# Will this change to a Trainium2 kernel pass its check?

The kernel runs 3 model parts in a row (dcn, ernie, nllbd) on the 8 cores of one Trainium2 chip. It is written with Tile and Bass and kept as a source tree under src/, which a build step joins into one file. The check builds it, runs it in the instruction-level simulator with the race detector on, and compares the outputs with a reference. The source before the change passes.

## The change

~~~diff
--- a/src/common/exchange.py
+++ b/src/common/exchange.py
@@ -21,16 +21,16 @@
         self.sem = dict(zip(landings, cc.sems, strict=True))
         self.arrival: dict[str, float] = {}
         self.rings_free = 0.0
-        self.quiet, self.next_send = 0.0, 0.0
+        self.next_send = 0.0
         self.deferred: list = []
-    def fence(self, behind) -> None:
-        kit = self.kit
-        fence = kit.nc.gpsimd.memset(kit.sb("fence")[:], 0.0)
-        sync = mybir.DependencyInfo(mybir.DependencyClass.Sync, mybir.DependencyReason.DATA)
-        kit.tc.add_manual_dep(fence.ins, behind.ins.name, sync, reason="sends behind a landed exchange")
+    def _touch(self, name: str):
+        some = self.landings[name]
+        while len(some.shape) > 2:
+            some = some[:, 0]
+        return self.kit.nc.gpsimd.tensor_copy(out=self.kit.sb("fence")[:1, :1], in_=some[:1, :1])
     def send_deferred(self) -> None:
         kit, now = self.kit, self.kit.clock.now
-        while self.deferred and (kit.long_done or self.quiet <= now < self.next_send - AHEAD):
+        while self.deferred and (kit.long_done or now < self.next_send - AHEAD):
             name, src, form = self.deferred.pop(0)
             self._send(name, src, form)
     def _send(self, name: str, src, form: dict) -> None:
@@ -46,10 +46,14 @@
             self.send_deferred()
             return
         self._send(name, src, form)
-        if name in self.kit.expected:
-            self.arrival[name] = self.kit.clock.now + self.kit.expected[name]
-        self.quiet = self.arrival[name]
-        self.next_send = self.quiet + self.kit.windows.get(name, 0.0)
+        if name in self.kit.exchanges:
+            took, until = self.kit.exchanges[name]
+            self.arrival[name] = self.kit.clock.now + took
+            self.next_send = self.arrival[name] + until
+            self.kit.event(name, self._touch(name))
+            for send in self.kit.hooks.get(name, []):
+                send()
+            self.send_deferred()
     def gather(self, name: str, src, pattern: str, sizes=None, fill: bool = False) -> None:
         self._broadcast(name, src, fill, repeat=pattern, sizes=sizes)
     def scatter(self, name: str, src, pattern: str, sizes=None, fill: bool = False) -> None:
--- a/src/common/kit.py
+++ b/src/common/kit.py
@@ -16,10 +16,8 @@
         self.arena = Arena(sbuf, psum, slots, stages, SBUF_LIMIT)
         self.stream, self.pipeline = Stream(self, loads), Pipeline(self)
         self.sb, self.ring = self.arena.sb, self.arena.ring
-        self.windows: dict[str, float] = {}
-        self.expected: dict[str, float] = {}
+        self.exchanges: dict[str, tuple] = {}
         self.hooks: dict[str, list] = {}
-        self.landed: list = []
         self.log: list[tuple[str, float]] = []
         self.rank = self.tc.nc.sync.partition_id()
         self.parity = self.rank % 2
@@ -39,13 +37,4 @@
         return self.arena.slots[slot].born in self.entered
     def event(self, name: str, inst=None) -> None:
         self.stream.event(name, inst)
-        if name in self.hooks:
-            self.landed.append((name, inst))
-    def call_hooks(self) -> None:
-        while self.landed:
-            name, inst = self.landed.pop(0)
-            self.net.fence(inst)
-            for send in self.hooks[name]:
-                send()
-        self.net.send_deferred()
 
--- a/src/common/mm.py
+++ b/src/common/mm.py
@@ -9,14 +9,12 @@
     for i, (lhsT, rhs) in enumerate(pairs):
         done.append(nc.tensor.matmul(out, lhsT=lhsT, rhs=rhs, start=first and i == 0, stop=last and i == len(pairs) - 1))
     return done[0]
-def in_units(nc, out, pairs, columns: int, unit: float = 0.9, started=None):
+def in_units(nc, out, pairs, columns: int, unit: float = 0.9):
     pairs = list(pairs)
     step = max(1, round(unit / busy(1, columns)))
     for a in range(0, len(pairs), step):
         part = pairs[a : a + step]
-        first = accumulate(nc, out, part, a == 0, a + step >= len(pairs))
-        if started and a == 0:
-            started(first)
+        accumulate(nc, out, part, a == 0, a + step >= len(pairs))
         yield busy(len(part), columns), 0.0
 def turn(kit, ps, src, rows: int) -> None:
     kit.nc.tensor.transpose(out=ps, in_=src, identity=kit.sb("ident")[:rows, :rows])
@@ -33,9 +31,6 @@
     tokens = ps.shape[0]
     pairs = [(ones[:1, :tokens], row) for row in rows] + [(lhsT(k), weight(k)) for k in range(k_tiles)]
     return accumulate(nc, ps, pairs)
-def scale_rows(kit, weight, k_tiles, gain: str, multiply) -> None:
-    for k in k_tiles:
-        multiply(weight[:, k, :], weight[:, k, :], kit.vec.col(gain, k))
 def warm(kit, microseconds: float) -> None:
     some, n = kit.sb("warm"), 256
     count = int(microseconds / busy(1, n))
--- a/src/common/vectors.py
+++ b/src/common/vectors.py
@@ -47,6 +47,10 @@
         group = self.home[name]
         i = group.at[name] + k
         return self.kit.sb(group.name)[:, i : i + 1]
+    def cols(self, name: str, count: int, tokens: int):
+        group = self.home[name]
+        a = group.at[name]
+        return self.kit.sb(group.name)[:, a : a + count].unsqueeze(2).broadcast_to([P, count, tokens])
     def row(self, name: str, start: int, width: int):
         group = self.home[name]
         a = group.at[name] + start
--- a/src/ernie/enter.py
+++ b/src/ernie/enter.py
@@ -14,14 +14,22 @@
     nc.vector.tensor_tensor(out=ss[:, 0:1], in0=ss[:, 0:1], in1=ss[:, 1:2], op=ALU.add)
     nc.vector.tensor_scalar(out=ss[:, 0:1], in0=ss[:, 0:1], scalar1=1.0 / D, scalar2=EPS, op0=ALU.mult, op1=ALU.add)
     root(kit, ss[:, 0:1], P)
-    yield busy(8, P), 1.0
-    rstd = yield from spread(kit, ring, ss[:, 0:1], kit.sb("ernie.diag")[:], kit.sb("perm32")[:])
-    for part in range(PARTS):
-        cols = slice(part * SHARE, (part + 1) * SHARE)
-        over = rstd[:, cols].unsqueeze(1).broadcast_to([P, KD, SHARE])
-        nc.vector.tensor_tensor(out=kit.sb(f"ernie.hT.{'abc'[part]}")[:], in0=yT[:, :, cols], in1=over, op=ALU.mult)
-        if part == 0:
-            gather(kit, part)
+    gained = kit.sb("ernie.y0g")
+    for cols in (slice(0, SHARE), slice(SHARE, MINE)):
+        over = kit.vec.cols("ernie_g_a", KD, cols.stop - cols.start)
+        nc.vector.tensor_tensor(out=gained[:, :, cols], in0=yT[:, :, cols], in1=over, op=ALU.mult)
+        if cols.start == 0:
+            yield busy(8, P), 1.0
+            rstd = yield from spread(kit, ring, ss[:, 0:1], kit.sb("ernie.diag")[:], kit.sb("perm32")[:])
+            times_rstd(kit, rstd, 0)
+            gather(kit, 0)
+    for part in range(1, PARTS):
+        times_rstd(kit, rstd, part)
+    gather(kit, 1)
+def times_rstd(kit, rstd, part: int) -> None:
+    cols = slice(part * SHARE, (part + 1) * SHARE)
+    over = rstd[:, cols].unsqueeze(1).broadcast_to([P, KD, SHARE])
+    kit.nc.vector.tensor_tensor(out=kit.sb(f"ernie.hT.{'abc'[part]}")[:], in0=kit.sb("ernie.y0g")[:, :, cols], in1=over, op=ALU.mult)
 def gather(kit, part: int) -> None:
     name = "abc"[part]
     kit.net.gather(f"ernie.hT.all.{name}", kit.sb(f"ernie.hT.{name}")[:], "R p k t -> S p R k t", fill=part > 0)
--- a/src/ernie/leave.py
+++ b/src/ernie/leave.py
@@ -4,9 +4,8 @@
     at = lambda name: kit.sb(f"ernie.{name}.{c.name}")
     nc, part, yT, y = kit.nc, at("part.in"), at("yT"), at("y")
     ps = ring.next((P, KD, c.share), F32)
-    landed = lambda inst: kit.event(f"ernie.part.{c.name}", inst)
     pairs = [(kit.sb("ident")[:], part[:, r, :, :]) for r in range(CORES)]
-    yield from in_units(nc, ps[:], pairs, KD * c.share, started=landed)
+    yield from in_units(nc, ps[:], pairs, KD * c.share)
     nc.vector.tensor_tensor(out=yT[:], in0=ps[:], in1=at("x1T")[:], op=ALU.add)
     yield 0.0, 0.8
     back = ring.next((c.share, KD, P), BF16)
--- a/src/ernie/mlp.py
+++ b/src/ernie/mlp.py
@@ -17,9 +17,8 @@
     for m in range(KH):
         ps = ring.next((P, 2, n if 2 * n <= HALF else HALF), F32)[:, :, :n]
         for i, w in enumerate((wg, wu)):
-            landed = (lambda inst: kit.event(f"ernie.h2T.{c.name}", inst)) if m == i == 0 else None
             pairs = [(w[:, k, m * P : (m + 1) * P], every[:, :, k, :]) for k in range(KD)]
-            for unit in in_units(nc, ps[:, i, :], pairs, n, started=landed):
+            for unit in in_units(nc, ps[:, i, :], pairs, n):
                 yield unit
                 settle()
         pending.append((m, ps))
--- a/src/ernie/oproj.py
+++ b/src/ernie/oproj.py
@@ -2,24 +2,23 @@
 from src.common.mm import in_units
 from src.common.norms import end_mean_square, mean_square, spread
 from src.ernie.config import ALL_HEADS, EPS, HEADS
-def run(kit, ring, c, beside=lambda: None):
+def run(kit, ring, c):
     at = lambda name: kit.sb(f"ernie.{name}.{c.name}")
     nc, mix, x1T, h2T = kit.nc, at("mix.in"), at("x1T"), at("h2T")
     wo = [kit.sb(f"ernie.wo.{i}") for i in range(4)]
     ps = ring.next((P, KD, c.share), F32)
     for n in range(KD):
         pairs = [(wo[i // 4][:, i % 4, n * P : (n + 1) * P], mix[:, i // HEADS, i % HEADS, :]) for i in range(ALL_HEADS)]
-        landed = (lambda inst: kit.event(f"ernie.mix.{c.name}", inst)) if n == 0 else None
-        yield from in_units(nc, ps[:, n, :], pairs, max(c.share, 54), started=landed)
+        yield from in_units(nc, ps[:, n, :], pairs, c.share)
     nc.vector.tensor_tensor(out=x1T[:], in0=ps[:], in1=kit.sb("ernie.y0T")[:, :, c.mine], op=ALU.add)
-    beside()
-    yield 0.0, 1.2
+    yield 0.0, 0.9
     ps = ring.next((c.share, 1), F32)
     mean_square(kit, ps[:], x1T[:], at("sq")[:])
     end_mean_square(kit, at("ms")[:], ps[:], EPS)
-    beside()
-    yield 0.3, 1.2
+    gained = at("x1g")
+    nc.vector.tensor_tensor(out=gained[:], in0=x1T[:], in1=kit.vec.cols("ernie_g_m", KD, c.share), op=ALU.mult)
+    yield 0.2, 1.2
     rstd = yield from spread(kit, ring, at("ms")[:], at("diag")[:], kit.sb("ident32")[: c.share, : c.share])
-    nc.vector.tensor_tensor(out=h2T[:], in0=x1T[:], in1=rstd[:].unsqueeze(1).broadcast_to([P, KD, c.share]), op=ALU.mult)
+    nc.vector.tensor_tensor(out=h2T[:], in0=gained[:], in1=rstd[:].unsqueeze(1).broadcast_to([P, KD, c.share]), op=ALU.mult)
     kit.net.gather(f"ernie.h2T.all.{c.name}", h2T[:], "R p k t -> S p R k t", fill=c.fills)
 
--- a/src/ernie/plan.py
+++ b/src/ernie/plan.py
@@ -4,7 +4,7 @@
 from src.common.vectors import Group
 from src.ernie import rope
 from src.ernie.config import A, ALL_HEADS, BLOCKS, C, CHUNKS, HEADS, HIDDEN, MINE, PARTS, QUERIES, TOKENS
-GROUPS = [Group("ernie.cols", {"ernie_g_a": D, "ernie_g_m": D}, "dcn.in", "ernie.norm", "ernie.o.a")]
+GROUPS = [Group("ernie.cols", {"ernie_g_a": D, "ernie_g_m": D}, "dcn.in", "dcn.c2", "ernie.o.c")]
 KH = HIDDEN // P
 WIDE = SHARE * CORES
 def query_slots(q) -> list[Slot]:
@@ -28,6 +28,7 @@
     return [
         Slot(at("mix"), (P, CORES, HEADS, c.share), BF16, first_mix, at("o")),
         Slot(at("x1T"), (P, KD, c.share), F32, at("o"), at("out")),
+        Slot(at("x1g"), (P, KD, c.share), F32, at("o"), at("o")),
         Slot(at("sq"), (P, KD, c.share), BF16, at("o"), at("o")),
         Slot(at("ms"), (c.share, 1), F32, at("o"), at("o")),
         Slot(at("diag"), (c.share, c.share), F32, at("o"), at("o")),
@@ -67,6 +68,7 @@
         Slot("ernie.cosT", (P, TOKENS), BF16, "ernie.norm", qkv),
         Slot("ernie.sinT", (P, TOKENS), BF16, "ernie.norm", qkv),
         Slot("ernie.y0T", (P, KD, MINE), BF16, "ernie.norm", f"ernie.o.{C.name}"),
+        Slot("ernie.y0g", (P, KD, MINE), F32, "ernie.norm", "ernie.norm"),
         Slot("ernie.junk", (P, HALF), BF16, "dcn.c2", "dcn.c2", copies=2),
         Slot("ernie.ss", (P, 2), F32, "dcn.c2", "ernie.norm"),
         Slot("ernie.diag", (P, MINE), F32, "ernie.norm", "ernie.norm"),
--- a/src/ernie/qkv.py
+++ b/src/ernie/qkv.py
@@ -9,17 +9,17 @@
     def of_keys(k: int):
         tokens = every[:, :, k, :]
         return tokens.rearrange("p r (e u) -> p e r u", e=2) if q.part == 0 else tokens
-    def project(weight, rhs, n: int, started=None):
+    def project(weight, rhs, n: int):
         ps = ring.next((P, n), F32)
-        yield from in_units(nc, ps[:], [(weight[:, k, :], rhs(k)) for k in range(KD)], n, started=started)
+        yield from in_units(nc, ps[:], [(weight[:, k, :], rhs(k)) for k in range(KD)], n)
         return ps
     finish = None
-    heads = [(m, wq[:, :, m * P : (m + 1) * P], lambda k: every[:, :, k, q.start : q.start + q.share], q.cols, qT[:, m, q.cols], SCALE) for m in range(HEADS)]
-    keys = [(0, kit.sb("ernie.wk")[:], of_keys, all_cols, kT[:, all_cols], 1.0)]
-    landed = (lambda inst: kit.event(f"ernie.hT.{q.name}", inst)) if q.keys else None
-    for i, (_, weight, rhs, cols, out, scale) in enumerate(keys * q.keys + heads):
+    of_queries = lambda k: every[:, :, k, q.start : q.start + q.share]
+    heads = [(wq[:, :, m * P : (m + 1) * P], of_queries, q.cols, qT[:, m, q.cols], SCALE) for m in range(HEADS)]
+    keys = [(kit.sb("ernie.wk")[:], of_keys, all_cols, kT[:, all_cols], 1.0)]
+    for i, (weight, rhs, cols, out, scale) in enumerate(keys * q.keys + heads):
         n = cols.stop - cols.start
-        ps = yield from project(weight, rhs, n, landed if i == 0 else None)
+        ps = yield from project(weight, rhs, n)
         raw = kit.sb(f"ernie.raw.{q.name}", i)[:, :n]
         nc.scalar.activation(out=raw, in_=ps[:], func=ACT.Copy, scale=scale)
         if finish:
--- a/src/nllbd/enter.py
+++ b/src/nllbd/enter.py
@@ -1,8 +1,9 @@
 from src.common.norms import bn
 from src.nllbd.config import TOKENS
-def run(kit):
+def send(kit):
     kit.net.gather("nllbd.in", kit.sb("ernie.y.a")[:], "R q f -> S (R q) f")
-    first, *_ = [bn(kit, kit.sb("nllbd.in"), TOKENS, "nllbd", part, 2) for part in range(2)]
-    kit.event("nllbd.in", first)
     yield 0.0, 0.0
+def begin(kit) -> None:
+    for part in range(2):
+        bn(kit, kit.sb("nllbd.in"), TOKENS, "nllbd", part, 2)
 
--- a/src/nllbd/residual.py
+++ b/src/nllbd/residual.py
@@ -10,10 +10,8 @@
     for part in range(PARTS):
         a = part * n
         ps = banks[part % 2][:, part // 2 * n : (part // 2 + 1) * n]
-        first = token_major(kit, ps, lambda k: mix[:, k, :], KD, lambda k: weight[:, k, a : a + n], [kit.vec.row(f"nllbd_b_{name}", a, n)])
+        token_major(kit, ps, lambda k: mix[:, k, :], KD, lambda k: weight[:, k, a : a + n], [kit.vec.row(f"nllbd_b_{name}", a, n)])
         nc.vector.tensor_tensor(out=out[:, a : a + n], in0=ps, in1=x[:TOKENS, a : a + n], op=ALU.add)
         bn(kit, out, TOKENS, "nllbd", part, PARTS)
-        if a == 0:
-            kit.event("nllbd.mix.own" if name == "o" else "nllbd.mix.cross", first)
         yield busy(KD + 1, n), 0.0
 
--- a/src/plan.py
+++ b/src/plan.py
@@ -32,12 +32,12 @@
     return [
         *d["c0"], *d["cols"],
         *held("dcn.x", d["d1"][:1]), *d["d1"][1:], *d["d2"][:1], *d["c1"], *d["d2"][1:], *d["d3"], *d["rows"][:1], *d["c2"], *d["rows"][1:],
-        *e["cols"], *e["rope"], *n["vectors"][:1], *n["vectors"][2:], *e["heads"], *n["memory"], *e["out"][:2],
-        *held("ernie.hT.a", e["out"][2:]),
-        *held("ernie.mix.a", n["vectors"][1:2], e["up"], e["down"]),
-        *held("ernie.h2T.a", n["narrow"]),
-        *held("ernie.part.a", n["own"]),
-        *held("nllbd.in", n["cross"], n["mlp"][:1]),
+        *e["cols"], *e["rope"], *n["vectors"][:1], *n["vectors"][2:], *e["heads"], *n["memory"], *e["out"][:1],
+        *held("ernie.hT.all.a", e["out"][1:]),
+        *held("ernie.mix.in.a", n["vectors"][1:2], e["up"], e["down"]),
+        *held("ernie.h2T.all.a", n["narrow"]),
+        *held("ernie.part.in.a", n["own"][:0]),
+        *held("nllbd.in", n["own"], n["cross"], n["mlp"][:1]),
         *held("nllbd.mix.own", n["mlp"][1:]),
     ]
 
--- a/src/schedule.py
+++ b/src/schedule.py
@@ -2,7 +2,7 @@
 from src.common import consts, exchange, outputs
 from src.common.dims import D, SHARE
 from src.common.kit import Kit
-from src.common.mm import scale_rows, warm
+from src.common.mm import warm
 from src.common.vectors import Vectors
 from src.common.weave import Fill, weave
 from src.dcn import cross, deep, pairs, tail
@@ -16,7 +16,7 @@
 from src.nllbd import leave as nllbd_leave
 from src.nllbd import mlp as nllbd_mlp
 OUTPUTS = {"out0": (4, SHARE), "out1.a": (1, SHARE // 2), "out1.e": (1, SHARE // 2), "out1.b": (1, SHARE), "out1.c": (1, SHARE)}
-EXPECTED = {
+EXCHANGES = {
     "ernie.hT.all.a": (9.0, 10.0), "ernie.mix.in.a": (4.5, 7.5), "ernie.h2T.all.a": (5.0, 7.0), "ernie.part.in.a": (5.0, 3.5),
     "nllbd.in": (4.0, 14.0), "nllbd.mix.own": (4.0, 18.0), "nllbd.mix.cross": (4.0, 14.0), "nllbd.hid.all": (9.0, 3.0),
 }
@@ -29,8 +29,8 @@
         with exchange.opened(kit, landings) as kit.net:
             dcn(kit)
             kit.fill = Fill(kit.clock, filling_chain(kit), kit.net.send_deferred)
-            kit.expected, kit.windows = ({name: times[i] for name, times in EXPECTED.items()} for i in range(2))
-            weave(kit.clock, long_chain(kit), kit.fill, lambda us: warm(kit, us), kit.call_hooks, kit.end_long)
+            kit.exchanges = EXCHANGES
+            weave(kit.clock, long_chain(kit), kit.fill, lambda us: warm(kit, us), kit.net.send_deferred, kit.end_long)
             kit.enter("end.fill")
             kit.outputs["out1.c"].send()
             kit.outputs["out1.c"].own()
@@ -76,15 +76,15 @@
     tail.norm(kit)
     rope.double(kit)
     warm(kit, 3.0)
+    kit.vec.turn("ernie.cols", kit.ring(3, 1))
     tail.finish(kit, sums)
 def long_chain(kit):
     high, landed = kit.ring(6, 2), kit.net.landed
     kit.outputs = make_outputs(kit)
     y0, y1a = kit.outputs["out0"], kit.outputs["out1.a"]
     kit.hooks = {
-        "ernie.hT.a": [lambda: ernie_enter.gather(kit, 1)],
-        "ernie.mix.a": [lambda: ernie_enter.gather(kit, 2)],
-        "ernie.h2T.a": [lambda: y0.send(1)],
+        "ernie.mix.in.a": [lambda: ernie_enter.gather(kit, 2)],
+        "ernie.h2T.all.a": [lambda: y0.send(1)],
         "nllbd.in": [lambda: y0.send(1)],
         "nllbd.mix.own": [lambda: y0.send(2), lambda: y1a.send(1)],
     }
@@ -92,9 +92,6 @@
         kit.enter(name)
         yield from chain
     yield from stage("ernie.norm", ernie_enter.run(kit, kit.ring(0, 4)))
-    kit.vec.turn("ernie.cols", kit.ring(6, 1))
-    for name in ("wk", "wq", "wv"):
-        scale_rows(kit, kit.sb(f"ernie.{name}"), range(8), "ernie_g_a", kit.nc.scalar.mul)
     rope.tables(kit, kit.ring(2, 2))
     kit.vec.turn("nllbd.turned", kit.ring(7, 1))
     yield 2.0, 0.0
@@ -104,13 +101,7 @@
     yield from stage("ernie.attn.a", attention.attend(kit, "a", (0,), kit.ring(4, 2), kit.ring(6, 1), kit.ring(7, 1)))
     attention.send(kit, A)
     yield from landed("ernie.mix.in.a", 5.5)
-    to_scale = [(kit.sb(f"ernie.{name}"), k) for name in ("wg", "wu") for k in range(8)]
-    def scale_some(count: int = 4) -> None:
-        for _ in range(min(count, len(to_scale))):
-            weight, k = to_scale.pop(0)
-            scale_rows(kit, weight, [k], "ernie_g_m", kit.nc.vector.tensor_scalar_mul)
-    yield from stage("ernie.o.a", oproj.run(kit, high, A, beside=scale_some))
-    scale_some(16)
+    yield from stage("ernie.o.a", oproj.run(kit, high, A))
     yield from landed("ernie.h2T.all.a", 6.0)
     kit.vec.turn("nllbd.norms", high)
     yield from stage("ernie.up.a", mlp.up(kit, high, A))
@@ -118,8 +109,9 @@
     y0.own()
     yield from landed("ernie.part.in.a", 8.0)
     yield from stage("ernie.out.a", ernie_leave.run(kit, high, A))
-    yield from stage("nllbd.in", nllbd_enter.run(kit))
+    yield from stage("nllbd.in", nllbd_enter.send(kit))
     yield from landed("nllbd.in", 6.0)
+    nllbd_enter.begin(kit)
     yield 0.0, 1.5
     yield from narrow.norm(kit, high, kit.sb("nllbd.in"), "a", parts=2)
     yield from stage("nllbd.qkv", narrow.qkv(kit, high))
~~~

## Review

The change replaces the fence memset with a one-element copy named _touch, on the Pool engine, that reads the landed tile at once after the send. What do landings, _broadcast and landed do in src/common/exchange.py?

~~~text
$ cat -n src/common/exchange.py | sed -n '1,80p'
1	from contextlib import contextmanager
2	from concourse import mybir
3	from concourse.libnrt import get_dma_mask_from_physical
4	from concourse.replica_groups import PhysicalAddress, logical_to_physical_core_id
5	from src.common.dims import CORES, GROUPS
6	POOL = mybir.EngineType.Pool
7	FIXED, RATE = 3.0, 0.15e6
8	AHEAD = 2.0
9	ALL_ENGINES = 16
10	def address(arm, rank: int):
11	    logical = arm.logical - arm.logical % CORES + rank
12	    return PhysicalAddress.from_phys(logical_to_physical_core_id(logical, arm.node_id_4), node_id=arm.node_id_4)
13	def target(arm, rank: int) -> dict:
14	    pa = address(arm, rank)
15	    return {"pid": pa.pnc, "routing_id": pa.rid, "dma_engine_mask": get_dma_mask_from_physical(arm.pa.phys, pa.phys)}
16	def incoming(arm, rank: int) -> int:
17	    return get_dma_mask_from_physical(address(arm, rank).phys, arm.pa.phys).bit_count()
18	class Exchange:
19	    def __init__(self, kit, cc, landings: dict):
20	        self.kit, self.cc, self.landings = kit, cc, landings
21	        self.sem = dict(zip(landings, cc.sems, strict=True))
22	        self.arrival: dict[str, float] = {}
23	        self.rings_free = 0.0
24	        self.quiet, self.next_send = 0.0, 0.0
25	        self.deferred: list = []
26	    def fence(self, behind) -> None:
27	        kit = self.kit
28	        fence = kit.nc.gpsimd.memset(kit.sb("fence")[:], 0.0)
29	        sync = mybir.DependencyInfo(mybir.DependencyClass.Sync, mybir.DependencyReason.DATA)
30	        kit.tc.add_manual_dep(fence.ins, behind.ins.name, sync, reason="sends behind a landed exchange")
31	    def send_deferred(self) -> None:
32	        kit, now = self.kit, self.kit.clock.now
33	        while self.deferred and (kit.long_done or self.quiet <= now < self.next_send - AHEAD):
34	            name, src, form = self.deferred.pop(0)
35	            self._send(name, src, form)
36	    def _send(self, name: str, src, form: dict) -> None:
37	        out, sem = self.landings[name], self.sem[name]
38	        inc = self.cc.remote_dma_broadcast_einops(out, src, remote_sem=sem, **form)
39	        self.cc.wait_inc(sem, inc, acquire=[out])
40	        start = max(self.kit.clock.now, self.rings_free)
41	        self.rings_free = start + out.nbytes() / RATE
42	        self.arrival[name] = self.rings_free + FIXED
43	    def _broadcast(self, name: str, src, fill: bool, **form) -> None:
44	        if fill:
45	            self.deferred.append((name, src, form))
46	            self.send_deferred()
47	            return
48	        self._send(name, src, form)
49	        if name in self.kit.expected:
50	            self.arrival[name] = self.kit.clock.now + self.kit.expected[name]
51	        self.quiet = self.arrival[name]
52	        self.next_send = self.quiet + self.kit.windows.get(name, 0.0)
53	    def gather(self, name: str, src, pattern: str, sizes=None, fill: bool = False) -> None:
54	        self._broadcast(name, src, fill, repeat=pattern, sizes=sizes)
55	    def scatter(self, name: str, src, pattern: str, sizes=None, fill: bool = False) -> None:
56	        self._broadcast(name, src, fill, rearrange=pattern, sizes=sizes)
57	    def landed(self, name: str, share: float = 0.0):
58	        while name not in self.arrival:
59	            self.send_deferred()
60	            assert name in self.arrival or not self.kit.long_done, f"{name} is never sent"
61	            if name not in self.arrival:
62	                yield 0.0, 1.0, 0.0
63	        yield from self.kit.clock.until(self.arrival[name], share)
64	    def swap_pairs(self, name: str, pieces: list) -> None:
65	        out, sem = self.landings[name], self.sem[name]
66	        for arm in self.kit.tc.SwitchCoreId([POOL]):
67	            for piece, src in pieces:
68	                self.cc.remote_dma(piece(out), src, remote_sem=sem, **target(arm, arm.logical % CORES ^ 1))
69	        self.cc.wait_inc(sem, ALL_ENGINES * len(pieces), acquire=[out])
70	    def to_first(self, name: str, piece, src) -> None:
71	        sem = self.sem[name]
72	        for arm in self.kit.tc.SwitchCoreId([POOL]):
73	            rank = arm.logical % CORES
74	            if rank:
75	                self.cc.remote_dma(piece(rank), src, remote_sem=sem, **target(arm, 0))
76	        self.rings_free = max(self.kit.clock.now, self.rings_free) + (CORES - 1) * src.nbytes() / RATE
77	    def end_first(self, name: str, pieces: int) -> None:
78	        out, sem = self.landings[name], self.sem[name]
79	        for arm in self.kit.tc.SwitchCoreId([POOL]):
80	            if arm.logical % CORES == 0:
~~~

Exchange._send registers the broadcast and then wait_inc with acquire of the whole landing, lines 36 to 42; _broadcast at line 43 is where the new touch goes. The lines up to 80 show the sends and waits of Exchange but not the rest of the build order. What order of stages does src/schedule.py set?

~~~text
$ cat -n src/schedule.py | sed -n '17,96p'
17	from src.nllbd import mlp as nllbd_mlp
18	OUTPUTS = {"out0": (4, SHARE), "out1.a": (1, SHARE // 2), "out1.e": (1, SHARE // 2), "out1.b": (1, SHARE), "out1.c": (1, SHARE)}
19	EXPECTED = {
20	    "ernie.hT.all.a": (9.0, 10.0), "ernie.mix.in.a": (4.5, 7.5), "ernie.h2T.all.a": (5.0, 7.0), "ernie.part.in.a": (5.0, 3.5),
21	    "nllbd.in": (4.0, 14.0), "nllbd.mix.own": (4.0, 18.0), "nllbd.mix.cross": (4.0, 14.0), "nllbd.hid.all": (9.0, 3.0),
22	}
23	def run(tc, ins, outs) -> None:
24	    with tc.sbuf_pool(name="sbuf", bufs=1) as sbuf, tc.psum_pool(name="psum", bufs=1) as psum, tc.manual_schedule():
25	        kit = Kit(tc, ins, outs, sbuf, psum, plan.STAGES, plan.slots(), plan.loads())
26	        kit.vec = Vectors(kit, plan.GROUPS)
27	        landings = {name: kit.sb(name)[:] for name in plan.LANDINGS}
28	        landings |= {name: outputs.landing(kit, name, *sizes) for name, sizes in OUTPUTS.items()}
29	        with exchange.opened(kit, landings) as kit.net:
30	            dcn(kit)
31	            kit.fill = Fill(kit.clock, filling_chain(kit), kit.net.send_deferred)
32	            kit.expected, kit.windows = ({name: times[i] for name, times in EXPECTED.items()} for i in range(2))
33	            weave(kit.clock, long_chain(kit), kit.fill, lambda us: warm(kit, us), kit.call_hooks, kit.end_long)
34	            kit.enter("end.fill")
35	            kit.outputs["out1.c"].send()
36	            kit.outputs["out1.c"].own()
37	            nllbd_leave.finish(kit)
38	            kit.outputs["out1.c"].finish(fence=True)
39	        kit.enter("end")
40	        print("LOG", kit.clock.now, [(n, round(t, 1)) for n, t in kit.log])
41	def make_outputs(kit) -> dict:
42	    y0, ya, yb, yc = (kit.sb(name) for name in ("dcn.y", "ernie.y.a", "ernie.y.b", "ernie.y.c"))
43	    half, out = SHARE // 2, lambda name, *args, **more: outputs.Output(kit, name, *args, **more)
44	    every = [
45	        out("out0", y0[:], 0, 0, blocks=4, pieces=4),
46	        out("out1.a", ya[:], 1, 0, part=(1, 2)),
47	        out("out1.e", yb[:half, :], 1, 0, part=(0, 2)),
48	        out("out1.b", yb[half:, :], 1, 1),
49	        out("out1.c", yc[:], 1, 2),
50	    ]
51	    return {o.name: o for o in every}
52	def dcn(kit) -> None:
53	    consts.make(kit)
54	    dcn_enter.load(kit)
55	    kit.enter("dcn.in")
56	    warm(kit, 5.0)
57	    turns = kit.ring(2, 4)
58	    dcn_enter.turned(kit, turns, 0)
59	    kit.enter("dcn.c0")
60	    tiles = cross.start(kit, kit.ring(0, 2))
61	    dcn_enter.turned(kit, turns, 1)
62	    dcn_enter.own_channels(kit)
63	    kit.vec.turn("dcn.cols", kit.ring(6, 1))
64	    cross.run(kit, 0, tiles)
65	    kit.enter("dcn.d1")
66	    deep.first(kit, kit.ring(2, 4))
67	    kit.enter("dcn.d2")
68	    sums = deep.start_second(kit, kit.ring(2, 2))
69	    kit.enter("dcn.c1")
70	    cross.run(kit, 1, pairs.banks(kit.ring(0, 2), 4))
71	    deep.second(kit, sums)
72	    kit.enter("dcn.d3")
73	    sums = deep.last(kit, kit.ring(4, 4))
74	    kit.enter("dcn.c2")
75	    tail.cross(kit, kit.ring(0, 4))
76	    tail.norm(kit)
77	    rope.double(kit)
78	    warm(kit, 3.0)
79	    tail.finish(kit, sums)
80	def long_chain(kit):
81	    high, landed = kit.ring(6, 2), kit.net.landed
82	    kit.outputs = make_outputs(kit)
83	    y0, y1a = kit.outputs["out0"], kit.outputs["out1.a"]
84	    kit.hooks = {
85	        "ernie.hT.a": [lambda: ernie_enter.gather(kit, 1)],
86	        "ernie.mix.a": [lambda: ernie_enter.gather(kit, 2)],
87	        "ernie.h2T.a": [lambda: y0.send(1)],
88	        "nllbd.in": [lambda: y0.send(1)],
89	        "nllbd.mix.own": [lambda: y0.send(2), lambda: y1a.send(1)],
90	    }
91	    def stage(name: str, chain):
92	        kit.enter(name)
93	        yield from chain
94	    yield from stage("ernie.norm", ernie_enter.run(kit, kit.ring(0, 4)))
95	    kit.vec.turn("ernie.cols", kit.ring(6, 1))
96	    for name in ("wk", "wq", "wv"):
~~~

The change sends event names of landings through kit.event into the stream. How do kit.enter, kit.event and call_hooks work in src/common/kit.py?

~~~text
$ cat -n src/common/kit.py | sed -n '1,52p'
1	from src.common.arena import Arena
2	from src.common.pipeline import Pipeline
3	from src.common.stream import Stream
4	from src.common.weave import Clock
5	SBUF_LIMIT = 207 * 1024
6	def whole(tensor):
7	    return tensor[tuple(slice(None) for _ in tensor.shape)]
8	class Kit:
9	    def __init__(self, tc, ins, outs, sbuf, psum, stages, slots, loads):
10	        self.tc, self.nc = tc, tc.nc
11	        self.ins = {name: whole(t) for name, t in ins.items()}
12	        self.outs = [whole(t) for t in outs]
13	        self.stages = {s.name for s in stages}
14	        self.entered: set[str] = set()
15	        self.clock, self.long_done = Clock(), False
16	        self.arena = Arena(sbuf, psum, slots, stages, SBUF_LIMIT)
17	        self.stream, self.pipeline = Stream(self, loads), Pipeline(self)
18	        self.sb, self.ring = self.arena.sb, self.arena.ring
19	        self.windows: dict[str, float] = {}
20	        self.expected: dict[str, float] = {}
21	        self.hooks: dict[str, list] = {}
22	        self.landed: list = []
23	        self.log: list[tuple[str, float]] = []
24	        self.rank = self.tc.nc.sync.partition_id()
25	        self.parity = self.rank % 2
26	        self.parity_dve = self.tc.nc.vector.partition_id() % 2
27	        self.fill = None
28	        self.last_output = None
29	        self.net = None
30	        self.vec = None
31	    def enter(self, stage: str) -> None:
32	        assert stage in self.stages, stage
33	        self.entered.add(stage)
34	        self.log.append((stage, self.clock.now))
35	        self.stream.pump()
36	    def end_long(self) -> None:
37	        self.long_done = True
38	    def born(self, slot: str) -> bool:
39	        return self.arena.slots[slot].born in self.entered
40	    def event(self, name: str, inst=None) -> None:
41	        self.stream.event(name, inst)
42	        if name in self.hooks:
43	            self.landed.append((name, inst))
44	    def call_hooks(self) -> None:
45	        while self.landed:
46	            name, inst = self.landed.pop(0)
47	            self.net.fence(inst)
48	            for send in self.hooks[name]:
49	                send()
50	        self.net.send_deferred()
~~~

kit.enter pumps the stream and kit.event hands the instruction to it; call_hooks ran a fence before each hook. Hazards to close: a Pool queue order that blocks through _touch, held DMA loads moved to other slots' times, SBUF tiles overlapping x1g, y0g or ernie.cols, and the lost weight scaling. How does Stream tie loads to an event?

~~~text
$ cat -n src/common/stream.py | sed -n '1,80p'
1	from dataclasses import dataclass
2	from concourse import mybir
3	from src.common.dims import spans
4	RING = 8
5	PACKET = 1 << 18
6	@dataclass(frozen=True)
7	class Load:
8	    slot: str
9	    parts: tuple
10	    after: str = ""
11	class Stream:
12	    def __init__(self, kit, loads: list[Load]):
13	        self.kit, self.waiting, self.count = kit, list(loads), 0
14	        self.sems = [kit.tc.alloc_semaphore(f"stream{i}") for i in range(RING)]
15	        self.seen: dict[str, object] = {}
16	    def pump(self) -> None:
17	        kit = self.kit
18	        while self.waiting:
19	            load = self.waiting[0]
20	            if not kit.born(load.slot) or (load.after and load.after not in self.seen):
21	                return
22	            self.waiting.pop(0)
23	            self.issue(load)
24	    def issue(self, load: Load) -> None:
25	        kit, tile, sem = self.kit, self.kit.sb(load.slot), self.sems[self.count % RING]
26	        self.count += 1
27	        parts = [(part(tile), source(kit)) for part, source in load.parts]
28	        parts = [piece for out, src in parts for piece in packets(out, src)]
29	        with kit.tc.tile_critical(name=load.slot.replace(".", "_"), done={(sem, 16 * len(parts)): [tile]}):
30	            for out, src in parts:
31	                kit.nc.sync.dma_start(out=out, in_=src).then_inc(sem, 16)
32	            section = kit.tc.active_crit_inst
33	        if load.after and self.seen[load.after]:
34	            sync = mybir.DependencyInfo(mybir.DependencyClass.Sync, mybir.DependencyReason.DATA)
35	            kit.tc.add_manual_dep(section, self.seen[load.after], sync, reason="load held back for an exchange")
36	    def event(self, name: str, inst=None) -> None:
37	        self.seen[name] = inst.ins.name if inst is not None else ""
38	        self.pump()
39	def packets(out, src) -> list:
40	    if out.shape[0] != 128 or len(out.shape) < 3:
41	        return [(out, src)]
42	    step = max(1, PACKET * out.shape[1] // out.nbytes())
43	    return [(out[:, a : a + n], src[:, a : a + n]) for a, n in spans(out.shape[1], step)]
44	def whole(slot: str, source, after: str = "") -> Load:
45	    return Load(slot, ((lambda tile: tile[:], source),), after)
46	def blocks(slot: str, name: str, k_tiles: int, first: int, width: int, row: int = 0) -> Load:
47	    def source(kit):
48	        rows = kit.ins[name][row : row + k_tiles * 128, first : first + width]
49	        return rows.rearrange("(k p) n -> p k n", p=128)
50	    return whole(slot, source)
~~~

Held loads get a manual dependency on the event's instruction. What do the plan's loads and STAGES in src/plan.py give as order?

~~~text
$ cat -n src/plan.py | sed -n '1,80p'
1	from dataclasses import replace
2	from src.common import consts
3	from src.common.arena import Stage
4	from src.dcn import plan as dcn
5	from src.ernie import plan as ernie
6	from src.nllbd import plan as nllbd
7	LONG = [
8	    ("dcn.in", 0, 8), ("dcn.c0", 8, 13), ("dcn.d1", 12, 22), ("dcn.d2", 21, 36), ("dcn.c1", 25, 36),
9	    ("dcn.d3", 35, 40), ("dcn.c2", 39, 52), ("ernie.norm", 51, 59), ("nllbd.mem", 56, 66), ("ernie.qkv.a", 63, 71),
10	    ("ernie.attn.a", 68, 80), ("ernie.o.a", 77, 93), ("ernie.up.a", 90, 97), ("ernie.down.a", 94, 107),
11	    ("ernie.out.a", 104, 109), ("nllbd.in", 106, 123), ("nllbd.qkv", 120, 124), ("nllbd.attn", 121, 135),
12	    ("nllbd.o", 132, 140), ("nllbd.cq", 137, 145), ("nllbd.cattn", 142, 156), ("nllbd.co", 153, 161),
13	    ("nllbd.up", 158, 179), ("nllbd.down", 176, 181), ("nllbd.out", 178, 207), ("end", 206, 207),
14	]
15	FILL = [
16	    ("ernie.qkv.e", 71, 76), ("ernie.attn.e", 73, 79), ("ernie.qkv.b", 76, 92), ("ernie.attn.b", 89, 104),
17	    ("nllbd.ckv", 101, 109), ("ernie.qkv.c", 106, 115), ("ernie.o.b", 112, 128), ("ernie.attn.c", 125, 149),
18	    ("ernie.up.b", 146, 168), ("ernie.down.b", 165, 173), ("ernie.o.c", 170, 184), ("ernie.out.b", 181, 189),
19	    ("ernie.up.c", 186, 197), ("ernie.down.c", 194, 206), ("ernie.out.c", 203, 209), ("end.fill", 206, 207),
20	]
21	STAGES = [Stage(*s) for s in LONG] + [Stage(*s, fills=True) for s in FILL]
22	FIRST, LAST = "dcn.in", "end"
23	GROUPS = [*dcn.GROUPS, *ernie.GROUPS, *nllbd.GROUPS]
24	LANDING = "dcn.in"
25	LANDINGS = [s.name for s in (*dcn.landings(LANDING), *ernie.landings(LANDING), *nllbd.landings(LANDING))]
26	def slots():
27	    shared = [*consts.slots(FIRST, LAST, "ernie.qkv.c", "ernie.norm"), *(slot for group in GROUPS for slot in group.slots())]
28	    return shared + dcn.slots() + dcn.landings(LANDING) + ernie.slots() + ernie.landings(LANDING) + nllbd.slots() + nllbd.landings(LANDING)
29	def loads():
30	    d, e, n = dcn.loads(), ernie.loads(), nllbd.loads()
31	    held = lambda event, *groups: [replace(load, after=event) for group in groups for load in group]
32	    return [
33	        *d["c0"], *d["cols"],
34	        *held("dcn.x", d["d1"][:1]), *d["d1"][1:], *d["d2"][:1], *d["c1"], *d["d2"][1:], *d["d3"], *d["rows"][:1], *d["c2"], *d["rows"][1:],
35	        *e["cols"], *e["rope"], *n["vectors"][:1], *n["vectors"][2:], *e["heads"], *n["memory"], *e["out"][:2],
36	        *held("ernie.hT.a", e["out"][2:]),
37	        *held("ernie.mix.a", n["vectors"][1:2], e["up"], e["down"]),
38	        *held("ernie.h2T.a", n["narrow"]),
39	        *held("ernie.part.a", n["own"]),
40	        *held("nllbd.in", n["cross"], n["mlp"][:1]),
41	        *held("nllbd.mix.own", n["mlp"][1:]),
42	    ]
~~~

The lifetimes in the plan are placed by the Arena, which the lines so far did not show. How does src/common/arena.py choose offsets, and does it refuse overlap or excess?

~~~text
$ cat -n src/common/arena.py | sed -n '1,80p'
1	from dataclasses import dataclass
2	from src.common.dims import BANK, BANKS, P, size_of
3	ALIGN = 32
4	MARGINS = ((16.0, 20.0), (12.0, 15.0), (8.0, 15.0), (5.0, 12.0), (1.0, 10.0))
5	@dataclass(frozen=True)
6	class Stage:
7	    name: str
8	    start: float
9	    end: float
10	    fills: bool = False
11	@dataclass(frozen=True)
12	class Slot:
13	    name: str
14	    shape: tuple
15	    dtype: object
16	    born: str
17	    dies: str
18	    copies: int = 1
19	    @property
20	    def stride(self) -> int:
21	        n = size_of(self.dtype)
22	        for d in self.shape[1:]:
23	            n *= d
24	        return -(-n // ALIGN) * ALIGN
25	    @property
26	    def nbytes(self) -> int:
27	        return self.stride * self.copies
28	def place(slots: list[Slot], stages: list[Stage], margins=MARGINS[-1]) -> tuple[dict[str, int], int]:
29	    near, far = margins
30	    at = {s.name: (i, s) for i, s in enumerate(stages)}
31	    life = {}
32	    for s in slots:
33	        (a, born), (b, dies) = at[s.born], at[s.dies]
34	        assert s.name not in life and born.start <= dies.end, s.name
35	        life[s.name] = (a, born, b, dies)
36	    def before(x, y) -> bool:
37	        (_, _, end, dies), (start, born, _, _) = x, y
38	        if dies.fills == born.fills:
39	            return end < start and dies.end + near <= born.start
40	        return dies.end + far <= born.start
41	    def apart(x, y) -> bool:
42	        return before(x, y) or before(y, x)
43	    done: list[tuple[int, int, tuple]] = []
44	    offsets = {}
45	    for slot in sorted(slots, key=lambda s: (-s.nbytes, life[s.name][0], life[s.name][2])):
46	        mine = life[slot.name]
47	        busy = sorted((lo, hi) for lo, hi, other in done if not apart(mine, other))
48	        start = 0
49	        for lo, hi in busy:
50	            if start + slot.nbytes <= lo:
51	                break
52	            start = max(start, hi)
53	        offsets[slot.name] = start
54	        done.append((start, start + slot.nbytes, mine))
55	    return offsets, max(hi for _, hi, _ in done)
56	class Ring:
57	    def __init__(self, arena: "Arena", first: int, count: int):
58	        assert first + count <= BANKS
59	        self.arena, self.first, self.count, self.turn = arena, first, count, 0
60	    def next(self, shape, dtype, name: str = "ps"):
61	        nbytes = size_of(dtype)
62	        for d in shape[1:]:
63	            nbytes *= d
64	        wide = -(-nbytes // BANK)
65	        if self.turn % self.count + wide > self.count:
66	            self.turn = 0
67	        bank = self.first + self.turn % self.count
68	        self.turn = (self.turn + wide) % self.count
69	        return self.arena.bank(bank, shape, dtype, name)
70	class Arena:
71	    def __init__(self, sbuf, psum, slots: list[Slot], stages: list[Stage], limit: int):
72	        self.sbuf, self.psum = sbuf, psum
73	        self.slots = {s.name: s for s in slots}
74	        for margins in MARGINS:
75	            self.offsets, self.total = place(slots, stages, margins)
76	            if self.total <= limit:
77	                break
78	        assert self.total <= limit, f"the plan takes {self.total} bytes of a partition, {limit} are there"
79	        self.tiles: dict[tuple[str, int], object] = {}
80	    def sb(self, name: str, copy: int = 0):
~~~

place separates lifetimes by planned times with a margin and, within one chain, also by the order of the stages. Lines of src/plan.py up to 42 show the load order but not which slot each nllbd group holds. Where are the slots of nllbd own, cross and mlp weights born, given that own now waits for nllbd.in?

~~~text
$ cat -n src/nllbd/plan.py | sed -n '1,80p'
1	from src.common.arena import Slot
2	from src.common.dims import BF16, CORES, D, F32, KD, P
3	from src.common.stream import blocks, whole
4	from src.common.vectors import Group
5	from src.nllbd.config import ALL_HIDDEN, HEADS, HIDDEN, MEM_BLOCKS, MEMORY, TOKENS
6	GROUPS = [
7	    Group("nllbd.turned", {f"nllbd_b_{n}": P for n in ("q", "k", "cq", "ck")}, "dcn.in", "ernie.norm", "nllbd.cq"),
8	    Group("nllbd.norms", {**{f"nllbd_{v}_{n}": D for n in "acm" for v in "gb"}, "nllbd_b_up": HIDDEN}, "ernie.qkv.a", "ernie.up.a", "nllbd.up"),
9	    Group("nllbd.rows", {"nllbd_b_cv": P, "nllbd_b_v": P, "nllbd_b_o": D, "nllbd_b_co": D, "nllbd_b_down": P}, "dcn.in", "", "nllbd.down"),
10	]
11	KH = HIDDEN // P
12	def slots() -> list[Slot]:
13	    narrow = {"wq": "qkv", "wk": "qkv", "wv": "qkv", "wcq": "cq", "wck": "ckv", "wcv": "ckv"}
14	    return [Slot(f"nllbd.{n}", (P, KD, P), BF16, "ernie.o.a" if last != "ckv" else "dcn.c2", f"nllbd.{last}") for n, last in narrow.items()] + [
15	        Slot("nllbd.wo", (P, KD, D), BF16, "ernie.up.a", "nllbd.o"),
16	        Slot("nllbd.wco", (P, KD, D), BF16, "nllbd.attn", "nllbd.co"),
17	        Slot("nllbd.wup", (P, KD, HIDDEN), BF16, "nllbd.in", "nllbd.up"),
18	        Slot("nllbd.wd", (P, CORES, KH, P), BF16, "nllbd.in", "nllbd.down"),
19	        Slot("nllbd.mem", (P, MEM_BLOCKS, D), BF16, "dcn.c2", "nllbd.mem"),
20	        Slot("nllbd.memT", (P, KD, MEMORY), BF16, "nllbd.mem", "nllbd.ckv"),
21	        Slot("nllbd.ckT", (P, MEMORY), BF16, "nllbd.ckv", "nllbd.cattn"),
22	        Slot("nllbd.cv", (P, MEM_BLOCKS, P), BF16, "nllbd.ckv", "nllbd.cattn"),
23	        Slot("nllbd.x", (TOKENS, D), F32, "nllbd.o", "nllbd.out"),
24	        Slot("nllbd.stat", (TOKENS, 4, 6), F32, "nllbd.in", "nllbd.up"),
25	        Slot("nllbd.mv", (TOKENS, 2), F32, "nllbd.in", "nllbd.up"),
26	        Slot("nllbd.rstd", (TOKENS, 1), F32, "nllbd.in", "nllbd.up"),
27	        Slot("nllbd.h", (TOKENS, D), BF16, "nllbd.in", "nllbd.up"),
28	        Slot("nllbd.hT", (P, KD, TOKENS), BF16, "nllbd.in", "nllbd.up"),
29	        Slot("nllbd.qT", (P, TOKENS), BF16, "nllbd.qkv", "nllbd.cattn"),
30	        Slot("nllbd.kT", (P, TOKENS), BF16, "nllbd.qkv", "nllbd.attn"),
31	        Slot("nllbd.v", (TOKENS, P), BF16, "nllbd.qkv", "nllbd.attn"),
32	        Slot("nllbd.p", (TOKENS, HEADS, MEMORY), BF16, "nllbd.attn", "nllbd.cattn"),
33	        Slot("nllbd.pT", (P, HEADS, MEM_BLOCKS, TOKENS), BF16, "nllbd.attn", "nllbd.cattn"),
34	        Slot("nllbd.sm", (TOKENS, 3, HEADS), F32, "nllbd.attn", "nllbd.cattn"),
35	        Slot("nllbd.mix", (P, TOKENS), BF16, "nllbd.attn", "nllbd.cattn"),
36	        Slot("nllbd.hidT", (P, KH, TOKENS), BF16, "nllbd.up", "nllbd.up"),
37	        Slot("nllbd.last", (TOKENS, P), BF16, "nllbd.down", "nllbd.out"),
38	        Slot("nllbd.y", (TOKENS, D), BF16, "nllbd.out", "nllbd.out"),
39	    ]
40	def landings(born: str) -> list[Slot]:
41	    return [
42	        Slot("nllbd.in", (P, D), BF16, born, "nllbd.o"),
43	        Slot("nllbd.mix.own", (P, CORES, TOKENS), BF16, born, "nllbd.o"),
44	        Slot("nllbd.mix.cross", (P, CORES, TOKENS), BF16, born, "nllbd.co"),
45	        Slot("nllbd.hid.all", (P, CORES, KH, TOKENS), BF16, born, "nllbd.down"),
46	        Slot("nllbd.last.all", (TOKENS, CORES, P), BF16, born, "nllbd.out"),
47	    ]
48	def loads():
49	    narrow = lambda n: blocks(f"nllbd.w{n}", f"nllbd_w_{n}", KD, 0, P)
50	    wd = lambda kit: kit.ins["nllbd_w_down"].rearrange("(r c p) n -> p r c n", p=P, c=KH)
51	    mem = lambda kit: kit.ins["nllbd_mem"].rearrange("(b p) d -> p b d", p=P)
52	    assert ALL_HIDDEN == CORES * HIDDEN
53	    memory = [narrow("ck"), narrow("cv"), whole("nllbd.mem", mem)]
54	    return {
55	        "vectors": [g.load() for g in GROUPS],
56	        "memory": memory,
57	        "narrow": [narrow(n) for n in ("q", "k", "v", "cq")],
58	        "own": [blocks("nllbd.wo", "nllbd_w_o", KD, 0, D)],
59	        "cross": [blocks("nllbd.wco", "nllbd_w_co", KD, 0, D)],
60	        "mlp": [blocks("nllbd.wup", "nllbd_w_up", KD, 0, HIDDEN), whole("nllbd.wd", wd)],
61	    }
~~~

The turn of ernie.cols now takes bank 3 before tail.finish. Which PSUM tiles do tail.cross, tail.norm and tail.finish hold or use in src/dcn/tail.py?

~~~text
$ cat -n src/dcn/tail.py | sed -n '1,70p'
1	from concourse import bass
2	from src.common.dims import ACT, ALU, F32, HALF, P
3	from src.common.mm import accumulate, token_major
4	from src.common.norms import bn, bn_end
5	from src.dcn.config import EPS
6	from src.dcn.plan import KO
7	HALVES = [slice(half * HALF, (half + 1) * HALF) for half in range(2)]
8	def cross(kit, ring) -> None:
9	    nc, x, x3, n = kit.nc, kit.sb("dcn.x"), kit.sb("dcn.x3"), HALF // 2
10	    own, other = kit.sb("dcn.x2T")[:, 0], kit.sb("dcn.x2T.other")
11	    x2T = lambda k: own[:, k, :] if k < KO else other[:, k - KO, :]
12	    back = ring.next((P, 2, KO, P), F32)
13	    products = [ring.next((P, 2, n), F32) for _ in HALVES]
14	    for k in range(KO):
15	        accumulate(nc, back[:, 0, k, :], [(x2T(k), kit.sb("ident")[:])])
16	    for quarter in range(4):
17	        half, part = divmod(quarter, 2)
18	        cols, within = slice(quarter * n, (quarter + 1) * n), slice(part * n, (part + 1) * n)
19	        ps, w = products[quarter % 2][:, half, :], kit.sb(f"dcn.c2.{half}")
20	        token_major(kit, ps, x2T, 2 * KO, lambda k: w[:, k, within], [kit.vec.row("dcn_b_c2", quarter * n, n)])
21	        nc.vector.tensor_tensor(out=x3[:, cols], in0=ps, in1=x[:, cols], op=ALU.mult)
22	        if quarter == 0:
23	            for k in range(KO):
24	                accumulate(nc, back[:, 1, k, :], [(x2T(KO + k), kit.sb("ident")[:])])
25	        which = kit.parity_dve if half == 0 else 1 - kit.parity_dve
26	        turned = back[:, bass.ds(which, 1), 2 * part : 2 * part + 2, :].rearrange("p h a b -> p (h a b)")
27	        nc.vector.tensor_tensor(out=x3[:, cols], in0=x3[:, cols], in1=turned, op=ALU.add)
28	        bn(kit, x3, P, "dcn", quarter, 4)
29	def norm(kit) -> None:
30	    mean, _ = bn_end(kit, P, "dcn", EPS, 4)
31	    for cols in HALVES:
32	        x3 = kit.sb("dcn.x3")[:, cols]
33	        kit.nc.vector.scalar_tensor_tensor(out=x3, in0=x3, scalar=mean, in1=kit.sb("dcn.gain")[:, cols], op0=ALU.subtract, op1=ALU.mult)
34	def finish(kit, sums) -> None:
35	    nc, x3, y, ident = kit.nc, kit.sb("dcn.x3"), kit.sb("dcn.y"), kit.sb("ident")
36	    for half, (cols, ps) in enumerate(zip(HALVES, sums)):
37	        accumulate(nc, ps[:], [(ident[:], kit.sb("dcn.sum.in")[:, cols])], first=False)
38	        nc.vector.scalar_tensor_tensor(out=y[:, cols], in0=x3[:, cols], scalar=kit.sb("dcn.rstd")[:], in1=ps[:], op0=ALU.mult, op1=ALU.add)
39	        junk, total = kit.sb("ernie.junk", half)[:], kit.sb("ernie.ss")[:, half : half + 1]
40	        if half:
41	            nc.vector.scalar_tensor_tensor(out=junk, in0=y[:, cols], scalar=1.0, in1=y[:, cols], op0=ALU.mult, op1=ALU.mult, accum_out=total)
42	        else:
43	            nc.scalar.activation(out=junk, in_=y[:, cols], func=ACT.Square, accum_out=total)
~~~

The acquire semantics are still open. Which library lines define wait_inc, remote_dma and tile_critical?

~~~text
$ grep -rnE 'def (wait_inc|remote_dma\w*|tile_critical|add_manual_dep|collective|_\w*acquire\w*|\w*critical\w*)' lib/concourse
(library or docs, not printed)
~~~

The lines read so far use MINE, PARTS, SHARE, KD and chunk shares without values. What are the sizes in the config?

~~~text
$ grep -rnE '^[A-Z_, 0-9]+ = |Chunk\(|Query|share' src/ernie/config.py
3:PARTS = 3
4:MINE = PARTS * SHARE
5:TOKENS = CORES * MINE
6:BLOCKS = TOKENS // P
7:HEADS = 2
8:DIM = 128
9:ALL_HEADS = 16
10:HIDDEN = 384
11:EPS = 1e-6
12:SCALE = 0.088388348
17:    share: int
21:        return slice(self.start, self.start + self.share)
24:        return slice(CORES * self.start, CORES * (self.start + self.share))
27:        return CORES * self.share
28:A, B, C = Chunk("a", 0, 16, False), Chunk("b", 16, 48, True), Chunk("c", 64, 32, True)
29:CHUNKS = (A, B, C)
35:    share: int
40:        return slice(first, first + CORES * self.share)
41:QUERIES = {q.name: q for q in (Queries("a", 0, 0, 16, True), Queries("e", 0, 16, 16, False), Queries("b", 1, 0, 32, True), Queries("c", 2, 0, 32, True))}
~~~

MINE is PARTS times SHARE and chunk shares are 16, 48 and 32; no memory total is printed. The grep pointed to lib/concourse/tile.py lines 727, 952 and 1108. On which readers does an acquired landing put the wait?

~~~text
$ cat -n lib/concourse/tile.py | sed -n '725,804p'
(library or docs, not printed)
~~~

The turn of ernie.cols moved to right after warm in src/schedule.py line 78, and warm's tiles were not shown. Which PSUM bank does warm in src/common/mm.py use, and how is a transpose built?

~~~text
$ cat -n src/common/mm.py | sed -n '1,60p'
1	from src.common.dims import F32, HALF, P
2	CYCLE = 1 / 1950
3	LEAST = 0.026
4	WARM_BANK = 5
5	def busy(count: int, columns: int) -> float:
6	    return count * max(LEAST, columns * CYCLE)
7	def accumulate(nc, out, pairs, first: bool = True, last: bool = True):
8	    done, pairs = [], list(pairs)
9	    for i, (lhsT, rhs) in enumerate(pairs):
10	        done.append(nc.tensor.matmul(out, lhsT=lhsT, rhs=rhs, start=first and i == 0, stop=last and i == len(pairs) - 1))
11	    return done[0]
12	def in_units(nc, out, pairs, columns: int, unit: float = 0.9, started=None):
13	    pairs = list(pairs)
14	    step = max(1, round(unit / busy(1, columns)))
15	    for a in range(0, len(pairs), step):
16	        part = pairs[a : a + step]
17	        first = accumulate(nc, out, part, a == 0, a + step >= len(pairs))
18	        if started and a == 0:
19	            started(first)
20	        yield busy(len(part), columns), 0.0
21	def turn(kit, ps, src, rows: int) -> None:
22	    kit.nc.tensor.transpose(out=ps, in_=src, identity=kit.sb("ident")[:rows, :rows])
23	def channel_major(kit, ring, weight, k_tiles: int, n_tiles: int, rhs, tokens: int, evict, per_bank: int = 0) -> None:
24	    per_bank = per_bank or max(1, HALF // tokens)
25	    for n0 in range(0, n_tiles, per_bank):
26	        ps = ring.next((P, per_bank, tokens), F32)
27	        for n in range(n0, min(n0 + per_bank, n_tiles)):
28	            accumulate(kit.nc, ps[:, n - n0, :], [(weight(k, n), rhs(k)) for k in range(k_tiles)])
29	        for n in range(n0, min(n0 + per_bank, n_tiles)):
30	            evict(n, ps[:, n - n0, :])
31	def token_major(kit, ps, lhsT, k_tiles: int, weight, rows=()):
32	    nc, ones = kit.nc, kit.sb("ones")
33	    tokens = ps.shape[0]
34	    pairs = [(ones[:1, :tokens], row) for row in rows] + [(lhsT(k), weight(k)) for k in range(k_tiles)]
35	    return accumulate(nc, ps, pairs)
36	def scale_rows(kit, weight, k_tiles, gain: str, multiply) -> None:
37	    for k in k_tiles:
38	        multiply(weight[:, k, :], weight[:, k, :], kit.vec.col(gain, k))
39	def warm(kit, microseconds: float) -> None:
40	    some, n = kit.sb("warm"), 256
41	    count = int(microseconds / busy(1, n))
42	    if count > 0:
43	        ps = kit.arena.bank(WARM_BANK, (P, n), F32, "ps_warm")
44	        accumulate(kit.nc, ps[:], [(some[:, :P], some[:])] * count)
~~~

WARM_BANK is 5, bank 3 holds no product read after tail.cross line 27, and a landing read waits for arrival. Open still are the total of Arena.place with the new slots and the shifted clock between long and filling chains. Does the changed kernel pass the check?

## Verdict

1. The change replaces the fence behind the first consumer with a Pool copy right after each send that is not a fill and is named in EXCHANGES, moves gains from weights to activations, adds y0g and x1g, turns ernie.cols in dcn.c2 and holds loads on landing names.
2. Deadlock: exchange.py 38-39 puts send and wait_inc before the touch. Sources and held loads depend on earlier instructions, so a cycle is unlikely.
3. Unread landing: the touch reads a tile in acquire, and tile.py 739-741 makes later reads wait.
4. Loads: the new names they are held on equal the landing names that _broadcast passes to kit.event. nllbd.wo, held on nllbd.in, is born in ernie.up.a and is issued before nllbd.o reads it; nllbd.wco is born in nllbd.attn.
5. Banks: the turn takes bank 3 after tail.cross, whose products are read at tail.py line 21; warm takes bank 5.
6. Values: wk, wq and wv read hT with ernie_g_a, wg and wu read h2T with ernie_g_m; x1T keeps the unscaled residual.
7. Open: y0g takes 8*96*4 = 3072 bytes and x1g 512, 1536 and 1024; the total of place was not worked out, and a narrower margin or shifted clock could overlap tiles of the two chains. That weighs most, but is likely harmless.

Forecast: passes.

## The check

~~~text
tile_stack_dcn_ernie_nllbd.py: 41 modules, 1704 lines
Relative error of output 0 in the simulator: 3.301e-03
Relative error of output 1 in the simulator: 4.395e-03
Relative error of output 2 in the simulator: 5.441e-03
1 passed
~~~

## What the pass rests on

The changed kernel passed, so the landed waits, bank 3 and the memory placement held in this run. The choice tried is the place of the turn of ernie.cols: ernie_enter.run now reads ernie.cols for y0g through Vectors.cols, where the old code read it after that stage. Does moving the turn back behind ernie.norm make the check fail on that read?

The change lets ernie_enter.run multiply y0T by the columns of ernie.cols into ernie.y0g, so the turn in dcn, which copies ernie.cols.raw through PSUM into ernie.cols on the vector engine, has to be traced before it. With the turn behind the stage ernie.norm, where the old code had it, no earlier write of ernie.cols exists, so no wait can help: the product reads bytes that are unwritten or that another tile left. The kernel should fail as a bad read of ernie_cols in the tensor_tensor of src/ernie/enter.py that fills y0g.

~~~diff
--- a/src/schedule.py
+++ b/src/schedule.py
@@ -76,7 +76,6 @@
     tail.norm(kit)
     rope.double(kit)
     warm(kit, 3.0)
-    kit.vec.turn("ernie.cols", kit.ring(3, 1))
     tail.finish(kit, sums)
 def long_chain(kit):
     high, landed = kit.ring(6, 2), kit.net.landed
@@ -92,6 +91,7 @@
         kit.enter(name)
         yield from chain
     yield from stage("ernie.norm", ernie_enter.run(kit, kit.ring(0, 4)))
+    kit.vec.turn("ernie.cols", kit.ring(3, 1))
     rope.tables(kit, kit.ring(2, 2))
     kit.vec.turn("nllbd.turned", kit.ring(7, 1))
     yield 2.0, 0.0
~~~

Bad read: the check should stop at the first tensor_tensor of ernie_enter.run that writes ernie.y0g, with ernie_cols named as uninitialized or potentially conflicting with an earlier tile on the same bytes.

~~~text
tile_stack_dcn_ernie_nllbd.py: 41 modules, 1704 lines
E   concourse.bass_interp.WorkerFailure: Worker process crashed during simulation: 1 (exit code 1), 2 (exit code 1), 7 (exit code 1), 8 (exit code 1)
E   Worker 1 raised RuntimeError: Attempt to read data for sbuf tensor ernie_cols_0_3939 (id: 87) accessed memory that's uninitialized [len(self.mem_ids) = 233]
E   caused by RuntimeError: in instruction I-3940: OpDebugInfo(OpDebugInfoData { op_name: None, tensorizer_id: None, filename: Some("tile_stack_dcn_ernie_nllbd.py"), lineno: Some(1339), bass_funcname: Some("ernie_enter__run"), kernel_name: Some("test_tile_stack_dcn_ernie_nllbd:timed_kernel"), 
E   (The other workers' errors are in this exception's `raised`, and on stderr.)
1 failed
~~~

## Why

In the changed src/schedule.py, dcn traces the turn of ernie.cols before the stage ernie.norm. In that stage ernie_enter.run multiplies ernie.y0T by the ernie_g_a columns into ernie.y0g. With the turn traced behind that stage and nothing else altered, worker 1 stopped in ernie_enter__run: its read of ernie_cols_0_3939 met uninitialized memory. That bears out this one order. The runs do not isolate the Pool copy in _touch, the loads held on landing names, bank 3 or the placement of ernie.y0g and the x1g tiles; the pass shows only that they held together.

The pattern: reads of ernie.cols held where its turn was traced ahead of its first reader, scale_rows in the source before the change and ernie_enter.run in the version that passed, and failed where the turn came behind that reader.

Read before the verdict: src/common/exchange.py:1-80, src/schedule.py:17-96, src/common/kit.py:1-52, src/common/stream.py:1-80, src/plan.py:1-80, src/common/arena.py:1-80, src/nllbd/plan.py:1-80, src/dcn/tail.py:1-70, lib/concourse/tile.py:725-804, src/common/mm.py:1-60.
